# Will this change to a Trainium2 kernel pass its check?

The kernel runs 3 model parts in a row (nomic, lumina, bloom560) on the 8 cores of one Trainium2 chip. It is written with Tile and Bass and kept as a source tree under src/, which a build step joins into one file. The check builds it, runs it in the instruction-level simulator with the race detector on, and compares the outputs with a reference. The source before the change passes.

## The change

~~~diff
--- a/src/bloom560/chain.py
+++ b/src/bloom560/chain.py
@@ -14,6 +14,8 @@
         lambda: tokens.partial(env, block("down")),
         None,
         None,
+        None,
+        None,
         lambda: (tokens.finish(env), center(x(), x())),
         lambda: scale(G_A, B_A),
         None,
@@ -22,6 +24,7 @@
         None,
         lambda: attend.flip(env),
         lambda: attend.values(env),
+        None,
         None,
         None,
         project,
--- a/src/bloom560/norm.py
+++ b/src/bloom560/norm.py
@@ -22,8 +22,8 @@
     v, t = env.nc.vector, columns(env)
     s = feature_sum(env, sq)
     var, rstd, tmp = t[:, 0:B], t[:, B : 2 * B], t[:, 2 * B : 3 * B]
-    v.tensor_scalar(out=var, in0=s[:], scalar1=1.0 / D, scalar2=EPS, op0=ALU.mult, op1=ALU.add)
-    rsqrt(env, var, rstd, tmp)
+    v.tensor_copy(var, s[:])
+    rsqrt(env, rstd, var, 1.0 / D, EPS, tmp)
     v.tensor_tensor(out=c[:], in0=c[:], in1=over_features(rstd), op=ALU.mult)
     v.tensor_tensor(out=c[:], in0=c[:], in1=per_feature(env, gain), op=ALU.mult)
     v.tensor_tensor(out=h, in0=c[:], in1=per_feature(env, bias), op=ALU.add)
--- a/src/common/norms.py
+++ b/src/common/norms.py
@@ -6,8 +6,7 @@
         nc.vector.bn_stats(stats[:, 6 * i : 6 * i + 6], x[:, i * chunk : (i + 1) * chunk])
     nc.vector.bn_aggr(mv, stats[:, 0 : 6 * n].rearrange("p (n s) -> p n s", s=6))
 def inverse_std(env, rstd, var, tmp, eps):
-    env.nc.vector.tensor_scalar(out=var, in0=var, scalar1=eps, scalar2=None, op0=ALU.add)
-    rsqrt(env, var, rstd, tmp)
+    rsqrt(env, rstd, var, 1.0, eps, tmp)
 def standardize(env, out, x, mean, rstd):
     env.nc.vector.tensor_scalar(out=out, in0=x, scalar1=mean, scalar2=rstd, op0=ALU.subtract, op1=ALU.mult)
 def affine(env, out, x, mean, rstd, gain, bias):
--- a/src/common/rope.py
+++ b/src/common/rope.py
@@ -2,10 +2,10 @@
 def load_block(queue, cc, ss, cos, sin, at, n, row):
     for dst, src in ((cc[:, at : at + n, 0:32], cos), (ss[:, at : at + n, 32:64], sin)):
         queue.dma_start(out=dst, in_=src[row(n * 128), :].rearrange("(i p) c -> p i c", p=128))
-def finish_tables(env, cc, ss):
-    nc = env.nc
-    nc.vector.tensor_copy(cc[:, :, 32:64], cc[:, :, 0:32])
-    nc.vector.tensor_scalar(out=ss[:, :, 0:32], in0=ss[:, :, 32:64], scalar1=-1.0, scalar2=None, op0=ALU.mult)
+def finish_block(env, cc, ss, at, n):
+    v, i = env.nc.vector, slice(at, at + n)
+    v.tensor_copy(cc[:, i, 32:64], cc[:, i, 0:32])
+    v.tensor_scalar(out=ss[:, i, 0:32], in0=ss[:, i, 32:64], scalar1=-1.0, scalar2=None, op0=ALU.mult)
 def turn(engine, out, x, cc, ss, a, b):
     wide = [x.shape[0], x.shape[1], x.shape[2], 64]
     half = wide[:3] + [32]
--- a/src/common/rsqrt.py
+++ b/src/common/rsqrt.py
@@ -1,13 +1,16 @@
 from concourse import mybir
 from src.common.types import ALU
-GUESS = 0x5F3759DF
-def rsqrt(env, x, y, t):
+GUESS = 0x5F3759DF + 0x3FC00000 - (1 << 32)
+def rsqrt(env, y, var, factor, eps, t):
     v, i32 = env.nc.vector, mybir.dt.int32
-    v.tensor_scalar(out=y.bitcast(i32), in0=x.bitcast(i32), scalar1=1, scalar2=-1, op0=ALU.logical_shift_right, op1=ALU.bitwise_xor)
+    v.tensor_scalar(out=var, in0=var, scalar1=-0.5 * factor, scalar2=-0.5 * eps, op0=ALU.mult, op1=ALU.add)
+    v.tensor_scalar(out=y.bitcast(i32), in0=var.bitcast(i32), scalar1=1, scalar2=-1, op0=ALU.logical_shift_right, op1=ALU.bitwise_xor)
     v.tensor_scalar_add_int(y.bitcast(i32), y.bitcast(i32), GUESS + 1)
-    v.tensor_scalar(out=x, in0=x, scalar1=-0.5, scalar2=None, op0=ALU.mult)
     for _ in range(3):
-        v.tensor_tensor(out=t, in0=y, in1=y, op=ALU.mult)
-        v.tensor_tensor(out=t, in0=t, in1=x, op=ALU.mult)
+        if y.shape[1] == 1:
+            v.scalar_tensor_tensor(out=t, in0=y, scalar=y, in1=var, op0=ALU.mult, op1=ALU.mult)
+        else:
+            v.tensor_tensor(out=t, in0=y, in1=y, op=ALU.mult)
+            v.tensor_tensor(out=t, in0=t, in1=var, op=ALU.mult)
         v.scalar_tensor_tensor(out=y, in0=t, scalar=1.5, in1=y, op0=ALU.add, op1=ALU.mult)
 
--- a/src/lumina/ffn.py
+++ b/src/lumina/ffn.py
@@ -23,14 +23,20 @@
     order = [(k, j) for k in range(4) for j in range(3)] if b < BLOCKS - 1 else [(k, j) for j in range(3) for k in range(4)]
     for k, j in order:
         env.nc.tensor.matmul(y[:, j, :], lhsT=hidT[:, k, whose, :], rhs=w[:, k, j * 512 : (j + 1) * 512], start=k == 0, stop=k == 3)
-    flat = y[:].rearrange("p a b -> p (a b)")
+    v, flat, mod5 = env.nc.vector, y[:].rearrange("p a b -> p (a b)"), env.stream.take("l.mod5")
     if b == 0:
         pe.copy(env, "act", acc[:], flat)
     elif b < BLOCKS - 1:
-        env.nc.vector.tensor_tensor(out=acc[:], in0=acc[:], in1=flat, op=ALU.add)
+        v.tensor_tensor(out=acc[:], in0=acc[:], in1=flat, op=ALU.add)
+        if b == BLOCKS - 2:
+            v.tensor_tensor(out=acc[:], in0=acc[:], in1=mod5[:], op=ALU.mult)
+            if whose == OWN:
+                v.tensor_tensor(out=acc[:], in0=acc[:], in1=env.sb("l.x1")[:], op=ALU.add)
     elif whose == OTHER:
-        env.nc.vector.tensor_tensor(out=env.sb("l.give")[:], in0=acc[:], in1=flat, op=ALU.add)
-        env.exchange.swap(env.sb("l.got")[:], env.sb("l.give")[:])
+        give = env.sb("l.give")
+        v.tensor_tensor(out=give[:], in0=flat, in1=mod5[:], op=ALU.mult)
+        v.tensor_tensor(out=give[:], in0=give[:], in1=acc[:], op=ALU.add)
+        env.exchange.swap(env.sb("l.got")[:], give[:])
     return y
 def run(env, beside, prepare):
     last, both = BLOCKS - 1, slice(0, 2)
--- a/src/lumina/finish.py
+++ b/src/lumina/finish.py
@@ -2,10 +2,8 @@
 from src.lumina.config import D
 W = D // 3
 def prepare(env):
-    v, acc, mod5 = env.nc.vector, env.arena.one("l.acc", 0), env.stream.take("l.mod5")
-    v.tensor_tensor(out=acc[:], in0=acc[:], in1=env.sb("l.got")[:], op=ALU.add)
-    v.tensor_tensor(out=acc[:], in0=acc[:], in1=mod5[:], op=ALU.mult)
-    v.tensor_tensor(out=acc[:], in0=acc[:], in1=env.sb("l.x1")[:], op=ALU.add)
+    acc = env.arena.one("l.acc", 0)
+    env.nc.vector.tensor_tensor(out=acc[:], in0=acc[:], in1=env.sb("l.got")[:], op=ALU.add)
 def finish(env, ff, spare):
     v, y, acc, mod5 = env.nc.vector, env.sb("l.y"), env.arena.one("l.acc", 0), env.stream.take("l.mod5")
     for j in range(3):
--- a/src/lumina/mix.py
+++ b/src/lumina/mix.py
@@ -14,16 +14,17 @@
         pe.copy(env, "act" if a else "dve", s[0:n, :, a, :], t[:])
     env.exchange.scatter((env.sb("l.recv")[:], s[:], "R p S a c -> S p a R c"), quiet=True)
 def project(env, beside):
-    nc, r, wide = env.nc, env.sb("l.recv"), env.stream.take("l.wide")
+    nc, r, third, wide = env.nc, env.sb("l.recv"), env.sb("l.third"), env.stream.take("l.wide")
+    for h in range(2):
+        nc.sync.dma_start(out=third[64 * h : 64 * (h + 1)], in_=r[0:64, 1, h::2, :])
     y = env.ps(plan.PROJ, [P, 3, 512], F32, "l.proj")
-    for i in range(4):
-        w = env.stream.take(f"l.wo{i}")
-        for q in range(2):
-            for a, k in ((0, P), (1, 64)):
-                for j in range(3):
-                    first, last = i == q == a == 0, i == 3 and q == a == 1
-                    nc.tensor.matmul(y[:, j, :], lhsT=r[0:k, a, 2 * i + q, :], rhs=w[0:k, a, q, j * 512 : (j + 1) * 512], start=first, stop=last)
-        env.stream.done(f"l.wo{i}")
+    pieces = [r[:, 0, i, :] for i in range(8)] + [third[:, i, :] for i in range(4)]
+    for i, lhsT in enumerate(pieces):
+        w = env.stream.take(f"l.wo{i // 2}")
+        for j in range(3):
+            nc.tensor.matmul(y[:, j, :], lhsT=lhsT, rhs=w[:, i % 2, j * 512 : (j + 1) * 512], start=i == 0, stop=i == 11)
+        if i % 2:
+            env.stream.done(f"l.wo{i // 2}")
     x1, t, h = env.sb("l.x1"), env.arena.fresh("l.ln"), env.sb("l.h")
     nc.vector.tensor_tensor(out=t[:], in0=y[:].rearrange("p a b -> p (a b)"), in1=wide[:, 0, :], op=ALU.mult)
     x = env.sb("n.ym")[:].unsqueeze(1).to_broadcast([P, 2, D // 2])
--- a/src/lumina/plan.py
+++ b/src/lumina/plan.py
@@ -38,6 +38,7 @@
         Buffer("l.mix", [P, NT, HEADS * 64], BF, L_ATT, L_MIX),
         Buffer("l.send", [P, 8, 2, P], BF, L_ATT, L_MIX),
         Buffer("l.recv", [P, 2, 8, P], BF, L_ATT, L_MIX),
+        Buffer("l.third", [P, 4, P], BF, L_MIX, L_MIX),
         Buffer("l.x1", [P, D], F32, L_MIX, L_OUT),
         Buffer("l.h", [P, D], BF, L_MIX, L_MIX),
         Buffer("l.ln", [P, D], F32, L_MIX, L_MIX),
@@ -72,8 +73,10 @@
     wo = env.ins["lumina_w_o"].rearrange("(r q) c -> q r c", q=HEADS * 64)
     out = []
     for i in range(4):
-        two = slice(2 * i, 2 * i + 2)
-        out.append(Load(f"l.wo{i}", [P, 2, 2, D], BF, [(lambda t: t[:, 0], wo[0:P, two]), (lambda t: t[0:64, 1], wo[P:, two])]))
+        out.append(Load(f"l.wo{i}", [P, 2, D], BF, [(lambda t: t[:], wo[0:P, 2 * i : 2 * i + 2])]))
+    for i in range(2):
+        parts = [(lambda t, h=h: t[64 * h : 64 * (h + 1)], wo[P:, 4 * i + h : 4 * i + 4 : 2]) for h in range(2)]
+        out.append(Load(f"l.wo{4 + i}", [P, 2, D], BF, parts))
     mods = env.nc.dram_tensor("l_mods", [MODS * KC, P], BF)
     flat = mods[:, :].rearrange("(m c) p -> m (c p)", m=MODS)
     wide = [(lambda t, m=m: t[:, m - 2, :], flat[m, :].partition_broadcast(P)) for m in range(2, 5)]
--- a/src/lumina/qkv.py
+++ b/src/lumina/qkv.py
@@ -20,8 +20,7 @@
     v, n, s = env.nc.vector, GROUP * 2 * HEADS, columns(env)
     var, rstd, tmp = s[:, 0:n], columns(env)[:, 0:n], s[:, n : 2 * n]
     v.reduce_sum(out=var, in_=sq.rearrange("p i a h e -> p (i a h) e"), axis=AX.X)
-    v.tensor_scalar(out=var, in0=var, scalar1=1.0 / 64, scalar2=EPS, op0=ALU.mult, op1=ALU.add)
-    rsqrt(env, var, rstd, tmp)
+    rsqrt(env, rstd, var, 1.0 / 64, EPS, tmp)
     return rstd
 def turn(env, att, i, raw, rstd):
     v, x = env.nc.vector, raw.rearrange("p i a h e -> p (i a) h e")
--- a/src/nomic/load.py
+++ b/src/nomic/load.py
@@ -19,8 +19,10 @@
     for at, n, row in row_blocks(env, 2):
         nc.sync.dma_start(out=xin[:, at : at + n, :], in_=ins["nomic_x"][row(n * P), :].rearrange("(i p) c -> p i c", p=P))
     for at, n, row in row_blocks(env, 1):
-        rope.load_block(nc.gpsimd, env.sb("n.cc"), env.sb("n.ss"), ins["nomic_cos"], ins["nomic_sin"], at, n, row)
-    rope.finish_tables(env, env.sb("n.cc"), env.sb("n.ss"))
+        rope.load_block(nc.scalar, env.sb("n.cc"), env.sb("n.ss"), ins["nomic_cos"], ins["nomic_sin"], at, n, row)
+def tables(env, own):
+    for at, n, _ in row_blocks(env, 1)[0 if own else 2 :][:2]:
+        rope.finish_block(env, env.sb("n.cc"), env.sb("n.ss"), at, n)
 def start_rows(env):
     q, x, xm, xx = env.nc.gpsimd, env.ins["nomic_x"], env.sb("n.xmain"), env.sb("n.xextra")
     w = D // segments.PARTS
--- a/src/nomic/qkv.py
+++ b/src/nomic/qkv.py
@@ -26,6 +26,8 @@
             load.flip_x(env, i + 1)
         if i < NR:
             tile(env, att, i)
+            if i % NT == 0:
+                load.tables(env, own=i == 0)
             turn(env, att, i)
         j = i - 2
         if 0 <= j < NT:
--- a/src/schedule.py
+++ b/src/schedule.py
@@ -34,8 +34,9 @@
         buffers = consts.buffers(LAST) + small.buffers(LAST) + segments.buffers(LAST) + attention.shared(HEADS, nconfig.ROWS, lconfig.ROWS, L_ATT) + [Buffer("ring", [P, RING // 2], BF, 0, LAST)]
         buffers += nplan.buffers() + lplan.buffers(LAST) + bplan.buffers()
         env.arena = Arena(stack, env.tc, buffers, LIMIT)
-        env.pid = env.nc.partition_id()
-        env.consts = Consts(env)
+        with env.tc.manual_schedule(engines={mybir.EngineType.Pool}):
+            env.pid = env.nc.partition_id()
+            env.consts = Consts(env)
         attention.clear(env)
         env.exchange = Exchange(env)
         ins = env.ins
@@ -97,9 +98,8 @@
     env.stream.allow("l.wide", "l.mod5")
     lmix.send(env)
     cache.tables(env)
-    for b in range(16):
-        cache.flip_keys(env, b)
-    lmix.project(env, lambda: pe.warm(env, lplan.WARM, 26, "l.warm"))
+    pe.warm(env, lplan.WARM, 26, "l.warm")
+    lmix.project(env, lambda: [cache.flip_keys(env, b) for b in range(16)])
     tokens.send(env)
     feed_forward(env)
 def feed_forward(env):
~~~

## Review

The diff alters rsqrt's signature, the rope tables, the lumina projection, the Pool start-up and chain slots. The new GUESS is negative, and added to the inverted shifted bits of a negative float it leaves the int32 range, so overflow behaviour matters. Where is tensor_scalar_add_int defined, and where are logical_shift_right and wrapping handled?

~~~text
$ grep -rnE 'tensor_scalar_add_int|logical_shift_right|wrap(s|ping|around)|saturat' lib/concourse
(library or docs, not printed)
~~~

The library marks tensor_scalar_add_int at bass.py:1246 as an exact add that wraps at the width of in0, so overflow alone does no harm. Which scalar immediates does bass.py accept there, negative ones included?

~~~text
$ cat -n lib/concourse/bass.py | sed -n '1244,1310p'
(library or docs, not printed)
~~~

For an int32 operand, the int add reduces an int immediate modulo 2^32. Open hazards: sign of the shift, pid on the scalar queue, Pool order, the l.third copy, scaled l.acc. The rope tables moved from gpsimd to the scalar queue and their finishing was split by row_blocks: which blocks does nomic/load.py return, and which does the new tables() select?

~~~text
$ cat -n src/nomic/load.py | sed -n '1,60p'
1	import concourse.bass as bass
2	from src.common import pe, rope, segments
3	from src.common.types import BF, CORES, P
4	from src.nomic import plan
5	from src.nomic.config import D, FIRST, KC, NR
6	def row_blocks(env, split):
7	    half = env.pid % 2
8	    other = (env.pid + 1) % 2
9	    out = []
10	    for at, h in ((0, half), (5, other)):
11	        n = 4 // split
12	        out += [(at + i * n, n, lambda n, h=h, i=i: bass.ds(h * 512 + FIRST + i * n, n)) for i in range(split)]
13	        out.append((at + 4, 1, lambda n, h=h: bass.ds(h * 128, n)))
14	    return out
15	def start(env):
16	    nc, ins, w, xin = env.nc, env.ins, env.sb("n.wqkv"), env.sb("n.xin")
17	    for i, name in enumerate(("k", "v", "q")):
18	        nc.scalar.dma_start(out=w[:, :, i * 192 : (i + 1) * 192], in_=ins[f"nomic_w_{name}"].rearrange("(k p) c -> p k c", p=P))
19	    for at, n, row in row_blocks(env, 2):
20	        nc.sync.dma_start(out=xin[:, at : at + n, :], in_=ins["nomic_x"][row(n * P), :].rearrange("(i p) c -> p i c", p=P))
21	    for at, n, row in row_blocks(env, 1):
22	        rope.load_block(nc.gpsimd, env.sb("n.cc"), env.sb("n.ss"), ins["nomic_cos"], ins["nomic_sin"], at, n, row)
23	    rope.finish_tables(env, env.sb("n.cc"), env.sb("n.ss"))
24	def start_rows(env):
25	    q, x, xm, xx = env.nc.gpsimd, env.ins["nomic_x"], env.sb("n.xmain"), env.sb("n.xextra")
26	    w = D // segments.PARTS
27	    for h in range(2):
28	        q.dma_start(out=xm[64 * h : 64 * h + 64, :], in_=x[bass.ds(env.pid * 64 + FIRST + 512 * h, 64), :])
29	        for j in range(segments.PARTS):
30	            at = segments.ROWS * j + 16 * h
31	            q.dma_start(out=xx[at : at + 16, :], in_=x[bass.ds(env.pid * 16 + 128 * h, 16), j * w : (j + 1) * w])
32	    for i, name in enumerate(("g_a", "b_a", "g_m", "b_m")):
33	        v = env.ins["nomic_" + name]
34	        q.dma_start(out=env.sb("n.vec")[:, i, :], in_=v[:].partition_broadcast(P))
35	        for j in range(segments.PARTS):
36	            at = segments.ROWS * j
37	            q.dma_start(out=env.sb("n.vecx")[at : at + 32, i, :], in_=v[j * w : (j + 1) * w].partition_broadcast(32))
38	def flip_x(env, i):
39	    t = env.ps(plan.XT, [P, KC, P], BF, "n.xt")
40	    for k in range(KC):
41	        pe.transpose(env, t[:, k, :], env.sb("n.xin")[:, i, k * P : (k + 1) * P])
42	    pe.copy(env, "dve" if i % 2 else "act", env.sb("n.xT")[:, :, i * P : (i + 1) * P], t[:])
~~~

Row blocks (0,4),(4,1),(5,4),(9,1) split into own and other pairs. In nomic/qkv.py, which tile i reads which rows of the rope tables, and could a turn come before the second tables() pass at i equal to NT?

~~~text
$ cat -n src/nomic/qkv.py | sed -n '1,80p'
1	from src.common import pe, rope
2	from src.common.types import F32, P
3	from src.nomic import load, plan
4	from src.nomic.config import HEADS, KC, NR, NT
5	def tile(env, att, i):
6	    nc, xT, w = env.nc, env.sb("n.xT"), env.sb("n.wqkv")
7	    ps = env.ps(plan.QKV, [P, 2, 512], F32, "n.qkv")
8	    kv, q = ps[:, 0, 0:384], ps[:, 1, 0:192]
9	    xt = [xT[:, k, i * P : (i + 1) * P] for k in range(KC)]
10	    pe.accumulate(env, kv, [(xt[k], w[:, k, 0:384]) for k in range(KC)])
11	    if i < NT:
12	        pe.accumulate(env, q, [(xt[k], w[:, k, 384:576]) for k in range(KC)])
13	    pe.copy(env, "act", att.kv[:, i, :, 0:64], kv.rearrange("p (h e) -> p h e", e=64))
14	    if i < NT:
15	        pe.copy(env, "act", att.qn[:, i, :, 0:64], q.rearrange("p (h e) -> p h e", e=64))
16	def turn(env, att, i):
17	    cc, ss = env.sb("n.cc")[:, i : i + 1, :], env.sb("n.ss")[:, i : i + 1, :]
18	    for x in (att.kv[:, i, 0:HEADS, 0:64], att.qn[:, i, :, 0:64] if i < NT else None):
19	        if x is not None:
20	            a, b = (env.arena.next("n.rope")[:].unsqueeze(1) for _ in range(2))
21	            rope.turn(env.nc.vector, x.unsqueeze(1), x.unsqueeze(1), cc, ss, a, b)
22	def run(env, att):
23	    load.flip_x(env, 0)
24	    for i in range(NR + 2):
25	        if i + 1 < NR:
26	            load.flip_x(env, i + 1)
27	        if i < NR:
28	            tile(env, att, i)
29	            turn(env, att, i)
30	        j = i - 2
31	        if 0 <= j < NT:
32	            att.flip_queries(j, 1)
33	        if j >= 0 and j % 2:
34	            att.flip_keys(j - 1, 2)
~~~

In lumina/mix.py, what is the layout of l.recv, who reads or writes it, and what stands around the projection?

~~~text
$ cat -n src/lumina/mix.py | sed -n '1,60p'
1	from src.common import norms, pe
2	from src.common.small import columns
3	from src.common.types import ALU, BF, F32, P
4	from src.lumina import plan
5	from src.lumina.config import D, EPS, HEADS, KC, NT
6	def send(env):
7	    mix, s = env.sb("l.mix"), env.sb("l.send")
8	    env.nc.gpsimd.memset(s[64:P, :, 1, :], 0.0)
9	    for a, (lo, hi) in enumerate(((0, 128), (128, HEADS * 64))):
10	        n = hi - lo
11	        t = env.ps(plan.MIXT, [n, NT, P], BF, "l.mixt")
12	        for i in range(NT):
13	            pe.transpose(env, t[:, i, :], mix[:, i, lo:hi])
14	        pe.copy(env, "act" if a else "dve", s[0:n, :, a, :], t[:])
15	    env.exchange.scatter((env.sb("l.recv")[:], s[:], "R p S a c -> S p a R c"), quiet=True)
16	def project(env, beside):
17	    nc, r, wide = env.nc, env.sb("l.recv"), env.stream.take("l.wide")
18	    y = env.ps(plan.PROJ, [P, 3, 512], F32, "l.proj")
19	    for i in range(4):
20	        w = env.stream.take(f"l.wo{i}")
21	        for q in range(2):
22	            for a, k in ((0, P), (1, 64)):
23	                for j in range(3):
24	                    first, last = i == q == a == 0, i == 3 and q == a == 1
25	                    nc.tensor.matmul(y[:, j, :], lhsT=r[0:k, a, 2 * i + q, :], rhs=w[0:k, a, q, j * 512 : (j + 1) * 512], start=first, stop=last)
26	        env.stream.done(f"l.wo{i}")
27	    x1, t, h = env.sb("l.x1"), env.arena.fresh("l.ln"), env.sb("l.h")
28	    nc.vector.tensor_tensor(out=t[:], in0=y[:].rearrange("p a b -> p (a b)"), in1=wide[:, 0, :], op=ALU.mult)
29	    x = env.sb("n.ym")[:].unsqueeze(1).to_broadcast([P, 2, D // 2])
30	    nc.vector.tensor_tensor(out=x1[:].rearrange("p (a b) -> p a b", a=2), in0=t[:].rearrange("p (a b) -> p a b", a=2), in1=x, op=ALU.add)
31	    c = columns(env)
32	    norms.moments(env, c[:, 24:26], c[:, 0:18], x1[:], 512)
33	    norms.inverse_std(env, c[:, 26:27], c[:, 25:26], c[:, 27:28], EPS)
34	    nc.scalar.copy(t[:], x1[:])
35	    norms.affine(env, h[:], t[:], c[:, 24:25], c[:, 26:27], wide[:, 2, :], wide[:, 1, :])
36	    beside()
37	    for i in range(2):
38	        ps = env.ps(plan.ROWT, [P, KC // 2, P], BF, "l.rowt")
39	        for k in range(KC // 2):
40	            at = (i * KC // 2 + k) * P
41	            pe.transpose(env, ps[:, k, :], h[:, at : at + P])
42	        pe.copy(env, "act" if i else "dve", env.sb("l.hT")[:, 0, i * KC // 2 : (i + 1) * KC // 2, :], ps[:])
43	    env.exchange.swap(env.sb("l.hT")[:, 1], env.sb("l.hT")[:, 0])
~~~

In lumina/plan.py, which loads and buffer lifetimes surround l.wo, l.recv and l.mod5?

~~~text
$ cat -n src/lumina/plan.py | sed -n '1,80p'
1	import concourse.bass as bass
2	from src.common import attention
3	from src.common.arena import Buffer
4	from src.common.stages import L_ATT, L_FFN, L_MIX, L_OUT, L_QKV, N_FFN, N_LOAD, N_MIX, N_OUT
5	from src.common.stream import Load
6	from src.common.types import BF, F32, P
7	from src.lumina.config import BLOCK, BLOCKS, D, HEADS, HIDDEN, KC, KZ, MODS, NR, NT
8	COND, MOD, BIAS, WIDE, WARM = (7, 1, 1), (0, 1, 1), (4, 2, 1), (6, 1, 1), (5, 1, 1)
9	QKV, TR0 = (0, 2, 2), (6, 1, 2)
10	ATT = {"s0": ((0, 1, 3), (3, 1, 3)), "s": ((0, 1, 1), (1, 1, 1)), "st": (2, 2, 2), "pv": (6, 2, 1), "tr": (0, 1, 1), "tr0": TR0}
11	MIXT = (6, 1, 2)
12	PROJ, ROWT = (0, 3, 1), (3, 1, 2)
13	GATE, UP, DOWN = (0, 1, 1), (1, 1, 1), (2, 3, 1)
14	def buffers(last):
15	    w = 3 * HEADS * 64
16	    return attention.buffers("l.", NT, NR, HEADS, L_QKV, L_ATT) + [
17	        Buffer("l.cond", [P, 64], BF, N_LOAD, N_MIX),
18	        Buffer("l.rows", [KC, 2, P], BF, N_LOAD, N_MIX),
19	        Buffer("l.mod", [P, 9], F32, N_LOAD, N_MIX),
20	        Buffer("l.modall", [P, 8, 9], F32, N_LOAD, L_FFN),
21	        Buffer("l.identf", [P, P], F32, N_LOAD, L_MIX),
22	        Buffer("l.mod0", [P, KC], BF, N_MIX, L_QKV),
23	        Buffer("l.modrows", [MODS * KC, P], BF, N_FFN, N_FFN),
24	        Buffer("l.modf", [P, MODS * KC], F32, N_MIX, N_FFN),
25	        Buffer("l.wide", [P, 3, D], BF, L_MIX, L_MIX),
26	        Buffer("l.mod5", [P, D], BF, L_MIX, L_OUT),
27	        Buffer("l.wf", [P, KZ, w], BF, N_MIX, L_QKV),
28	        Buffer("l.brow", [1, w], BF, N_MIX, L_QKV),
29	        Buffer("l.fold", [P, w], BF, N_MIX, N_FFN, copies=2),
30	        Buffer("l.angles", [P, 2, NR, 32], BF, N_LOAD, N_FFN),
31	        Buffer("l.gains", [P, 2, 64], BF, N_LOAD, N_FFN),
32	        Buffer("l.cc", [P, NR, 2, 64], BF, N_MIX, L_QKV),
33	        Buffer("l.ss", [P, NR, 2, 64], BF, N_MIX, L_QKV),
34	        Buffer("l.z", [P, 8, KZ, P], BF, N_OUT, L_QKV),
35	        Buffer("l.raw", [P, 2, 2, HEADS, 64], BF, L_QKV, L_QKV, copies=2),
36	        Buffer("l.sq", [P, 2, 2, HEADS, 64], BF, L_QKV, L_QKV, copies=2),
37	        Buffer("l.rope", [P, 4, HEADS, 64], BF, L_QKV, L_QKV, copies=2),
38	        Buffer("l.mix", [P, NT, HEADS * 64], BF, L_ATT, L_MIX),
39	        Buffer("l.send", [P, 8, 2, P], BF, L_ATT, L_MIX),
40	        Buffer("l.recv", [P, 2, 8, P], BF, L_ATT, L_MIX),
41	        Buffer("l.x1", [P, D], F32, L_MIX, L_OUT),
42	        Buffer("l.h", [P, D], BF, L_MIX, L_MIX),
43	        Buffer("l.ln", [P, D], F32, L_MIX, L_MIX),
44	        Buffer("l.lnf", [P, D // 3], F32, L_OUT, L_OUT, copies=2),
45	        Buffer("l.hT", [P, 2, KC, P], BF, L_ATT, L_FFN),
46	        Buffer("l.hidT", [P, BLOCK // P, 2, P], BF, L_FFN, L_FFN, copies=2),
47	        Buffer("l.th", [P, 2, 2, P], BF, L_FFN, L_FFN, copies=2),
48	        Buffer("l.tmp", [P, 2, 2, P], F32, L_FFN, L_FFN, copies=2),
49	        Buffer("l.acc", [P, D], F32, L_FFN, L_OUT, copies=2),
50	        Buffer("l.give", [P, D], BF, L_FFN, L_OUT),
51	        Buffer("l.got", [P, D], BF, L_ATT, L_OUT),
52	        Buffer("l.y", [P, D], BF, L_OUT, last),
53	    ]
54	def chunks(w, row, n):
55	    return w[row : row + n * P, :].rearrange("(k p) c -> p k c", p=P)
56	def early_loads(ins):
57	    mod = ins["lumina_w_mod"]
58	    out = [Load(f"l.wmod{i}", [P, 2, 9 * P], BF, [(lambda t: t[:], chunks(mod, 2 * i * P, 2))]) for i in range(KC // 2)]
59	    parts = []
60	    for i, n in enumerate(("k", "q", "v")):
61	        parts.append((lambda t, i=i: t[:, :, i * 192 : (i + 1) * 192], chunks(ins["lumina_w_" + n], 0, KC)))
62	    return out + [Load("l.wqkv", [P, KC, 3 * HEADS * 64], BF, parts)]
63	def block_loads(env, i):
64	    at = (env.pid % 2) * (HIDDEN // 2) + ((env.pid // 2 + i) % BLOCKS) * BLOCK
65	    out = []
66	    for n in ("gate", "up"):
67	        src = env.ins["lumina_w_" + n][:, bass.ds(at, BLOCK)].rearrange("(k p) c -> p k c", p=P)
68	        out.append(Load(f"l.{n}{i}", [P, KC, BLOCK], BF, [(lambda t: t[:], src)]))
69	    src = env.ins["lumina_w_down"][bass.ds(at, BLOCK), :].rearrange("(k p) c -> p k c", p=P)
70	    return out + [Load(f"l.down{i}", [P, 4, D], BF, [(lambda t: t[:], src)])]
71	def loads(env, cache, beside):
72	    wo = env.ins["lumina_w_o"].rearrange("(r q) c -> q r c", q=HEADS * 64)
73	    out = []
74	    for i in range(4):
75	        two = slice(2 * i, 2 * i + 2)
76	        out.append(Load(f"l.wo{i}", [P, 2, 2, D], BF, [(lambda t: t[:, 0], wo[0:P, two]), (lambda t: t[0:64, 1], wo[P:, two])]))
77	    mods = env.nc.dram_tensor("l_mods", [MODS * KC, P], BF)
78	    flat = mods[:, :].rearrange("(m c) p -> m (c p)", m=MODS)
79	    wide = [(lambda t, m=m: t[:, m - 2, :], flat[m, :].partition_broadcast(P)) for m in range(2, 5)]
80	    wide = [Load("l.wide", [P, 3, D], BF, wide, buffer="l.wide"), Load("l.mod5", [P, D], BF, [(lambda t: t[:], flat[5, :].partition_broadcast(P))], buffer="l.mod5")]
~~~

In schedule.py, how is the whole kernel ordered, and where does partition_id stand?

~~~text
$ cat -n src/schedule.py | sed -n '1,80p'
1	from contextlib import ExitStack
2	from concourse import mybir
3	from concourse.masks import make_identity
4	from src.bloom560 import cache, chain, tokens
5	from src.bloom560 import plan as bplan
6	from src.common import attention, consts, pe, segments, small
7	from src.common.arena import Arena, Buffer
8	from src.common.consts import Consts
9	from src.common.exchange import Exchange
10	from src.common.stages import L_ATT, LAST
11	from src.common.stream import Stream
12	from src.common.types import BF, P
13	from src.lumina import config as lconfig
14	from src.lumina import ffn as lffn
15	from src.lumina import finish as lfinish
16	from src.lumina import fold, modulate
17	from src.lumina import mix as lmix
18	from src.lumina import plan as lplan
19	from src.lumina import qkv as lqkv
20	from src.nomic import config as nconfig
21	from src.nomic import ffn as nffn
22	from src.nomic import finish as nfinish
23	from src.nomic import load as nload
24	from src.nomic import mix as nmix
25	from src.nomic import plan as nplan
26	from src.nomic import qkv as nqkv
27	from src.nomic import rows
28	from src.nomic.config import HEADS, NR, NT
29	LIMIT = 206 * 1024
30	BY_HAND = {mybir.EngineType.PE, mybir.EngineType.DVE, mybir.EngineType.Activation}
31	RING = 96 * 1024
32	def run(env):
33	    with ExitStack() as stack:
34	        buffers = consts.buffers(LAST) + small.buffers(LAST) + segments.buffers(LAST) + attention.shared(HEADS, nconfig.ROWS, lconfig.ROWS, L_ATT) + [Buffer("ring", [P, RING // 2], BF, 0, LAST)]
35	        buffers += nplan.buffers() + lplan.buffers(LAST) + bplan.buffers()
36	        env.arena = Arena(stack, env.tc, buffers, LIMIT)
37	        env.pid = env.nc.partition_id()
38	        env.consts = Consts(env)
39	        attention.clear(env)
40	        env.exchange = Exchange(env)
41	        ins = env.ins
42	        att = attention.Attention(env, "n.", NT, NR, HEADS, nplan.ATT, env.sb("n.mix"), NT)
43	        nload.start(env)
44	        segments.start(env)
45	        modulate.start(env)
46	        nload.start_rows(env)
47	        fold.tables_start(env)
48	        make_identity(env.nc, env.sb("l.identf")[:])
49	        env.mods, rest = lplan.loads(env, bplan.cache_loads(ins), bplan.loads(ins))
50	        loads = lplan.early_loads(ins) + nplan.loads(ins) + rest
51	        env.stream = Stream(env, loads, "ring")
52	        env.stream.pump()
53	        with env.tc.manual_schedule(engines=BY_HAND):
54	            nomic(env, att)
55	            lumina(env)
56	def nomic(env, att):
57	    pe.warm(env, nplan.WARM, 12, "n.warm")
58	    nqkv.run(env, att)
59	    modulate.condition(env)
60	    att.run()
61	    nmix.send(env)
62	    modulate.own_part(env)
63	    fold.tables(env)
64	    fold.prepare(env)
65	    for c in range(lconfig.KZ):
66	        fold.weights(env, c)
67	    pe.warm(env, nplan.WARM, 12, "n.warm")
68	    nmix.project(env, lambda: beside_norm(env))
69	    for b in range(nffn.BLOCKS):
70	        nffn.up(env, b)
71	        beside_nomic(env, b)
72	    rows.main_norm(env, nffn.down(env), env.sb("n.hm")[:], env.sb("n.ym")[:], 2)
73	    nfinish.hand_over(env, lconfig.EPS, env.sb("l.z"))
74	    for q in range(1, 4):
75	        nffn.up_extra(env, q)
76	    y = nffn.down_extra(env)
77	    pe.warm(env, nplan.WARM, 14, "n.warm")
78	    rows.extra_norm(env, y[:], env.sb("n.hx")[:], env.sb("n.yx")[:], 2)
79	def beside_norm(env):
80	    fold.bias(env)
~~~

In common/exchange.py, what orders the readers of a received buffer such as l.recv, and does that cover a DMA on the sync queue as a reader?

~~~text
$ cat -n src/common/exchange.py | sed -n '1,80p'
1	from concourse import mybir
2	from concourse.libnrt import PhysicalAddress, get_dma_mask_from_physical, logical_to_physical_core_id
3	from concourse.replica_groups import get_hbm_peer
4	from src.common.types import CORES, EVERYONE
5	POOL = [mybir.EngineType.Pool]
6	ARMS = 256
7	def core_of(arm, rank):
8	    logical = arm.logical - arm.logical % CORES + rank
9	    to = PhysicalAddress.from_phys(logical_to_physical_core_id(logical, arm.node_id_4, trn_type="TRN2"))
10	    return to, get_dma_mask_from_physical(arm.pa.phys, to.phys)
11	class Exchange:
12	    def __init__(self, env):
13	        self.env, self.tc, self.serial = env, env.tc, 0
14	    def _quiet(self, tile, quiet):
15	        if quiet:
16	            self.env.stream.hold_next(tile)
17	    def _open(self, outs, stream):
18	        return self.tc.collective(replica_groups=EVERYONE, shared_outs=outs, sems=1, stream=stream)
19	    def _send(self, moves, how, stream=None, quiet=False):
20	        outs = [d for d, _, _ in moves]
21	        self._quiet(outs[0], quiet)
22	        with self._open(outs, stream) as cc:
23	            total = 0
24	            for dst, src, pattern in moves:
25	                total += cc.remote_dma_broadcast_einops(dst, src, remote_sem=cc.sems[0], **{how: pattern})
26	            cc.wait_inc(cc.sems[0], total, acquire=outs)
27	    def gather(self, *moves, **how):
28	        self._send(moves, "repeat", **how)
29	    def scatter(self, *moves, **how):
30	        self._send(moves, "rearrange", **how)
31	    def _alone(self):
32	        self.serial += 1
33	        return f"alone{self.serial}"
34	    def swap(self, dst, src, quiet=False):
35	        self._quiet(dst, quiet)
36	        with self._open([dst], self._alone()) as cc:
37	            for arm in self.tc.SwitchCoreId(POOL, n=ARMS // 2):
38	                peer = get_hbm_peer(arm.pa)
39	                cc.remote_dma(
40	                    dst, src, remote_sem=cc.sems[0], pid=peer.peer_pid, routing_id=peer.peer_routing_id, dma_engine_mask=peer.peer_dma_mask
41	                )
42	            cc.wait_inc(cc.sems[0], 16, acquire=[dst])
43	    def to_first(self, slots, src):
44	        whole = [s for s in slots]
45	        with self._open(whole, self._alone()) as cc:
46	            for arm in self.tc.SwitchCoreId(POOL, n=ARMS):
47	                rank = arm.logical % CORES
48	                first, mask = core_of(arm, 0)
49	                cc.remote_dma(slots[rank], src, remote_sem=cc.sems[0], pid=first.pnc, routing_id=first.rid, dma_engine_mask=mask)
50	                if rank == 0:
51	                    masks = [get_dma_mask_from_physical(core_of(arm, r)[0].phys, first.phys) for r in range(CORES)]
52	                    cc.wait_inc(cc.sems[0], sum(m.bit_count() for m in masks), acquire=whole)
~~~

l.recv is named in acquire= of the wait_inc at exchange.py:26. In lumina/ffn.py, which acc does each half use, in which block order, and when is the OTHER half of the last block computed?

~~~text
$ cat -n src/lumina/ffn.py | sed -n '1,70p'
1	from src.common import glu, pe
2	from src.common.types import ALU, BF, F32, P
3	from src.lumina import plan
4	from src.lumina.config import BLOCKS, D, KC
5	OWN, OTHER = 0, 1
6	def product(env, b, half, rows, name, role):
7	    w, hT = env.stream.take(f"l.{name}{b}"), env.sb("l.hT")
8	    t = env.ps(role, [P, 2, rows.stop - rows.start, P], F32, f"l.{name}")
9	    for j in range(2):
10	        at = (2 * half + j) * P
11	        pe.accumulate(env, t[:, j], [(w[:, k, at : at + P], hT[:, rows, k, :]) for k in range(KC)])
12	    return t
13	def hidden(env, b, half, rows, hidT, beside):
14	    gate = product(env, b, half, rows, "gate", plan.GATE)
15	    beside()
16	    up = product(env, b, half, rows, "up", plan.UP)
17	    n = rows.stop - rows.start
18	    th, tmp = (env.arena.next(x)[:, :, 0:n] for x in ("l.th", "l.tmp"))
19	    glu.gated(env, hidT[:, 2 * half : 2 * half + 2, rows], gate[:], up[:], th, tmp)
20	    beside()
21	def down(env, b, hidT, whose):
22	    w, y, acc = env.stream.take(f"l.down{b}"), env.ps(plan.DOWN, [P, 3, 512], F32, "l.down"), env.arena.one("l.acc", whose)
23	    order = [(k, j) for k in range(4) for j in range(3)] if b < BLOCKS - 1 else [(k, j) for j in range(3) for k in range(4)]
24	    for k, j in order:
25	        env.nc.tensor.matmul(y[:, j, :], lhsT=hidT[:, k, whose, :], rhs=w[:, k, j * 512 : (j + 1) * 512], start=k == 0, stop=k == 3)
26	    flat = y[:].rearrange("p a b -> p (a b)")
27	    if b == 0:
28	        pe.copy(env, "act", acc[:], flat)
29	    elif b < BLOCKS - 1:
30	        env.nc.vector.tensor_tensor(out=acc[:], in0=acc[:], in1=flat, op=ALU.add)
31	    elif whose == OTHER:
32	        env.nc.vector.tensor_tensor(out=env.sb("l.give")[:], in0=acc[:], in1=flat, op=ALU.add)
33	        env.exchange.swap(env.sb("l.got")[:], env.sb("l.give")[:])
34	    return y
35	def run(env, beside, prepare):
36	    last, both = BLOCKS - 1, slice(0, 2)
37	    older = None
38	    for b in range(BLOCKS):
39	        hidT = env.arena.next("l.hidT")
40	        for half in range(2):
41	            hidden(env, b, half, both if b < last else slice(OTHER, OTHER + 1), hidT, beside)
42	            if b:
43	                down(env, b - 1, older, (OTHER, OWN)[half])
44	                beside()
45	        if 0 < b < last:
46	            env.stream.done(f"l.gate{b}")
47	            env.stream.done(f"l.up{b}")
48	        if b > 1:
49	            env.stream.done(f"l.down{b - 1}")
50	        older = hidT
51	    down(env, last, older, OTHER)
52	    beside()
53	    for half in range(2):
54	        hidden(env, last, half, slice(OWN, OWN + 1), older, beside)
55	    prepare()
56	    return down(env, last, older, OWN)
~~~

In lumina/finish.py, does finish add the last own block scaled by mod5 onto acc only once, as the moved scaling needs?

~~~text
$ cat -n src/lumina/finish.py | sed -n '1,40p'
1	from src.common.types import ALU, CORES
2	from src.lumina.config import D
3	W = D // 3
4	def prepare(env):
5	    v, acc, mod5 = env.nc.vector, env.arena.one("l.acc", 0), env.stream.take("l.mod5")
6	    v.tensor_tensor(out=acc[:], in0=acc[:], in1=env.sb("l.got")[:], op=ALU.add)
7	    v.tensor_tensor(out=acc[:], in0=acc[:], in1=mod5[:], op=ALU.mult)
8	    v.tensor_tensor(out=acc[:], in0=acc[:], in1=env.sb("l.x1")[:], op=ALU.add)
9	def finish(env, ff, spare):
10	    v, y, acc, mod5 = env.nc.vector, env.sb("l.y"), env.arena.one("l.acc", 0), env.stream.take("l.mod5")
11	    for j in range(3):
12	        cols, t = slice(j * W, (j + 1) * W), env.arena.next("l.lnf")
13	        v.tensor_tensor(out=t[:], in0=ff[:, j, :], in1=mod5[:, cols], op=ALU.mult)
14	        v.tensor_tensor(out=y[:, cols], in0=t[:], in1=acc[:, cols], op=ALU.add)
15	        a = spare[j]
16	        env.exchange.to_first([a[:, r, :] for r in range(CORES)], y[:, cols])
17	        for h in range(2):
18	            out = env.outs[1][512 * h : 512 * (h + 1), cols].rearrange("(o j) c -> j o c", j=64)
19	            env.nc.sync.dma_start(out=out, in_=a[64 * h : 64 * h + 64])
~~~

In bloom560/plan.py, which loads ride beside the blocks, and which buffers and banks does the plan give?

~~~text
$ cat -n src/bloom560/plan.py | sed -n '1,80p'
1	from src.bloom560.config import B, C, HEADS, HIDDEN, KC, PAST, ROWS, VECS
2	from src.common.arena import Buffer
3	from src.common.stages import L_ATT, L_FFN, L_MIX, L_OUT
4	from src.common.stream import Load
5	from src.common.types import BF, F32, P
6	VEC, KFLIP = (6, 1, 1), (6, 1, 2)
7	XT, GATE, UP, DOWN, SUM, QKV = (7, 1, 1), (6, 1, 1), (7, 1, 1), (6, 1, 1), (6, 1, 1), (7, 1, 1)
8	SCORE, NEW, PT, PV, WIDE, OUT, YT = (6, 1, 1), (7, 1, 1), (7, 1, 1), (6, 1, 1), (7, 1, 1), (7, 1, 1), (7, 1, 1)
9	def buffers():
10	    wide = [P, KC, B]
11	    return [
12	        Buffer("b.k", [P, B, HEADS, C, 64], BF, L_ATT, L_OUT),
13	        Buffer("b.v", [P, B, HEADS, C, 64], BF, L_ATT, L_OUT),
14	        Buffer("b.rows", [VECS, P], BF, L_ATT, L_FFN),
15	        Buffer("b.vec", [P, VECS], F32, L_ATT, L_OUT),
16	        Buffer("b.slope", [ROWS, 1], BF, L_ATT, L_FFN),
17	        Buffer("b.alibi", [ROWS, PAST], F32, L_ATT, L_FFN),
18	        Buffer("b.sel", [ROWS, P], BF, L_ATT, L_FFN),
19	        Buffer("b.stack", [ROWS, B], BF, L_ATT, L_FFN),
20	        Buffer("b.qz", [P, B, ROWS], BF, L_ATT, L_FFN),
21	        Buffer("b.pz", [P, ROWS], BF, L_ATT, L_FFN),
22	        Buffer("b.msg", [P, 192], BF, L_MIX, L_FFN),
23	        Buffer("b.msgs", [P, 8, 192], BF, L_MIX, L_FFN),
24	        Buffer("b.x1own", [P, KC * B], F32, L_MIX, L_FFN),
25	        Buffer("b.x1s", [P, 8, KC * B], F32, L_MIX, L_FFN),
26	        Buffer("b.lhid", [P, 4, B], BF, L_FFN, L_FFN),
27	        Buffer("b.x", wide, BF, L_FFN, L_OUT),
28	        Buffer("b.f32", wide, F32, L_FFN, L_OUT, copies=6),
29	        Buffer("b.x1", wide, F32, L_FFN, L_OUT),
30	        Buffer("b.sq", wide, BF, L_FFN, L_OUT, copies=3),
31	        Buffer("b.h", wide, BF, L_FFN, L_OUT),
32	        Buffer("b.qkv", [P, 3, B], F32, L_FFN, L_FFN),
33	        Buffer("b.s", [ROWS, PAST + 1], F32, L_FFN, L_FFN, copies=2),
34	        Buffer("b.p", [ROWS, PAST + 1], BF, L_FFN, L_FFN),
35	        Buffer("b.pT", [P, C, ROWS], BF, L_FFN, L_FFN),
36	        Buffer("b.d", [ROWS, B], BF, L_FFN, L_FFN),
37	        Buffer("b.mix", [P, B], BF, L_FFN, L_FFN),
38	        Buffer("b.mixall", [P, 8, B], BF, L_FFN, L_FFN),
39	        Buffer("b.hid", [P, HIDDEN // P, B], BF, L_FFN, L_OUT),
40	        Buffer("b.part", wide, F32, L_FFN, L_OUT),
41	        Buffer("b.parts", [P, 8, KC * B], F32, L_FFN, L_OUT),
42	        Buffer("b.y", wide, BF, L_FFN, L_OUT),
43	        Buffer("b.out", [B, KC, P], BF, L_FFN, L_OUT),
44	    ]
45	def rows_of(w):
46	    return w.rearrange("(k p) c -> p k c", p=P)
47	def cache_loads(ins):
48	    out = []
49	    for n in "kv":
50	        src = ins[f"bloom560_{n}_past"].rearrange("b h (p c) e -> p b h (c e)", c=C)
51	        parts = [(lambda t, h=h: t[:, :, h].rearrange("p b c e -> p b (c e)"), src[:, :, h]) for h in range(HEADS)]
52	        out.append(Load(f"b.{n}", [P, B, HEADS, C, 64], BF, parts, buffer=f"b.{n}"))
53	    return out
54	def loads(ins):
55	    parts = [(lambda t, i=i: t[:, :, i * P : (i + 1) * P], rows_of(ins[f"bloom560_w_{n}"])) for i, n in enumerate("qkv")]
56	    wqkv = Load("b.wqkv", [P, KC, 3 * P], BF, parts)
57	    wo = [Load(f"b.wo{i}", [P, 4, KC * P], BF, [(lambda t: t[:], rows_of(ins["bloom560_w_o"])[:, 4 * i : 4 * i + 4])]) for i in range(2)]
58	    up = Load("b.up", [P, KC, HIDDEN], BF, [(lambda t: t[:], rows_of(ins["bloom560_w_up"]))])
59	    down = Load("b.down", [P, HIDDEN // P, KC * P], BF, [(lambda t: t[:], rows_of(ins["bloom560_w_down"]))])
60	    return [(2, wqkv), (3, wo[0]), (3, wo[1]), (4, up), (4, down)]
~~~

In bloom560/cache.py, which PSUM banks and tiles does flip_keys use, now that it runs inside project after the matmuls?

~~~text
$ cat -n src/bloom560/cache.py | sed -n '1,70p'
1	from concourse import mybir
2	from src.bloom560 import plan
3	from src.bloom560.config import B, C, HEADS, PAST, ROWS, VECS
4	from src.common import pe
5	from src.common.types import ALU, BF, P
6	ROW_VECS = ("g_a", "b_a", "b_o", "g_m", "b_m", "b_down", "b_q", "b_k", "b_v", "b_up")
7	def start(env):
8	    rows, at = env.sb("b.rows"), 0
9	    for n in ROW_VECS:
10	        v = env.ins["bloom560_" + n]
11	        k = v.shape[0] // P
12	        env.nc.gpsimd.dma_start(out=rows[at : at + k, :], in_=v.rearrange("(k p) -> k p", p=P))
13	        at += k
14	    assert at == VECS
15	    s = env.sb("b.slope")
16	    for h in range(2):
17	        env.nc.gpsimd.dma_start(out=s[B * h : B * (h + 1), :], in_=env.ins["bloom560_slope"][h : h + 1].partition_broadcast(B))
18	def tables(env):
19	    nc = env.nc
20	    t = env.ps(plan.VEC, [P, VECS], BF, "b.vect")
21	    pe.transpose(env, t[:], env.sb("b.rows")[:])
22	    pe.copy(env, "dve", env.sb("b.vec")[:], t[:])
23	    dist, sel, stack, ident = env.sb("b.alibi"), env.sb("b.sel"), env.sb("b.stack"), env.consts.ident
24	    nc.gpsimd.iota(dist[:].bitcast(mybir.dt.int32), pattern=[[1, C], [C, P]], base=-PAST, channel_multiplier=0)
25	    nc.vector.tensor_copy(dist[:], dist[:].bitcast(mybir.dt.int32))
26	    nc.vector.tensor_scalar(out=dist[:], in0=dist[:], scalar1=env.sb("b.slope")[:], scalar2=None, op0=ALU.mult)
27	    nc.gpsimd.memset(sel[:], 1.0)
28	    for h, (base, step) in enumerate(((B - 1, -1), (-B, 1))):
29	        cols = sel[:, h * 64 : (h + 1) * 64]
30	        nc.gpsimd.affine_select(out=cols, in_=cols, compare_op=ALU.is_ge, fill=0.0, base=base, pattern=[[0, 64]], channel_multiplier=step)
31	    nc.vector.tensor_tensor(out=stack[:], in0=ident[0:ROWS, 0:B], in1=ident[0:ROWS, B:ROWS], op=ALU.add)
32	    nc.gpsimd.memset(env.sb("b.qz")[:], 0.0)
33	    nc.gpsimd.memset(env.sb("b.pz")[:], 0.0)
34	def keys(env, b):
35	    return env.stream.take("b.k")[:, b].rearrange("p h c e -> p (h c e)").rearrange("p (c k) -> p c k", c=C)
36	def flip_keys(env, b):
37	    t = env.ps(plan.KFLIP, [P, C, P], BF, "b.kflip")
38	    for c in range(C):
39	        for h in range(HEADS):
40	            pe.transpose(env, t[h * 64 : (h + 1) * 64, c, :], env.stream.take("b.k")[:, b, h, c, :])
41	    pe.copy(env, "act" if b % 2 else "dve", keys(env, b), t[:])
42	def spare(env):
43	    k, v = (env.stream.take(n)[:].rearrange("p b h c e -> p (b h c e)") for n in ("b.k", "b.v"))
44	    return [x.rearrange("p (o c) -> p o c", o=8) for x in (k[:, 0:4096], k[:, 4096:8192], v[:, 0:4096])]
~~~

Cache and wide loads own their buffers; KFLIP takes banks 6 and 7 against PROJ 0-2 and ROWT 3-4. The shift of a negative int32 stays open, and the scalar queue's use of pid is likely sound but not closed. The other checked hazards come out ordered, and the scaled l.acc equal in value up to small bf16 rounding. What does the check give?

## Verdict

1. rsqrt now seeds from bits of -x/2. With a logical shift these give b/2 + 0x3FC00000, which the new GUESS cancels; bass.py:1267 reduces an int immediate modulo 2^32 for this int32 operand. Signed shift treatment stays the heaviest open risk, likely logical.
2. Rope blocks (0,4),(4,1) and (5,4),(9,1) are finished at i=0 and i=5, before turn reads them. The scalar queue's pid and the manual Pool scope are open, likely sound.
3. l.third: slot 2i+s, half h, holds rank 4i+2s+h, matching l.wo4 and l.wo5. Its sync DMA reads the l.recv tile acquired at exchange.py:26, so Tile likely orders it.
4. flip_keys uses banks 6 and 7; PROJ has 0-2, ROWT 3-4. b.k, b.v and l.wide own their buffers.
5. Scaling distributes: own acc*mod5+x1 plus got plus last*mod5; give is acc*mod5+last*mod5, with small bf16 rounding.
6. l.third adds 1K; packing was not computed, likely fits.

Forecast: passes.

## The check

~~~text
tile_stack_nomic_lumina_bloom560.py: 43 modules, 1572 lines
Relative error of output 0 in the simulator: 3.608e-03
Relative error of output 1 in the simulator: 4.296e-03
Relative error of output 2 in the simulator: 5.831e-03
1 passed
~~~

## What the pass rests on

The check passed with relative errors 3.608e-03, 4.296e-03 and 5.831e-03, which does not show why. The finishing of n.cc and n.ss ahead of each turn is a candidate guard. Does rope.turn read columns 32 to 63 of cc and columns 0 to 31 of ss, which finish_block writes?

~~~text
$ cat -n src/common/rope.py | sed -n '1,30p'
1	from src.common.types import ALU
2	def load_block(queue, cc, ss, cos, sin, at, n, row):
3	    for dst, src in ((cc[:, at : at + n, 0:32], cos), (ss[:, at : at + n, 32:64], sin)):
4	        queue.dma_start(out=dst, in_=src[row(n * 128), :].rearrange("(i p) c -> p i c", p=128))
5	def finish_block(env, cc, ss, at, n):
6	    v, i = env.nc.vector, slice(at, at + n)
7	    v.tensor_copy(cc[:, i, 32:64], cc[:, i, 0:32])
8	    v.tensor_scalar(out=ss[:, i, 0:32], in0=ss[:, i, 32:64], scalar1=-1.0, scalar2=None, op0=ALU.mult)
9	def turn(engine, out, x, cc, ss, a, b):
10	    wide = [x.shape[0], x.shape[1], x.shape[2], 64]
11	    half = wide[:3] + [32]
12	    cc, ss = cc.unsqueeze(2), ss.unsqueeze(2)
13	    engine.tensor_tensor(out=a, in0=x, in1=cc.to_broadcast(wide), op=ALU.mult)
14	    engine.tensor_tensor(out=b[:, :, :, 0:32], in0=x[:, :, :, 32:64], in1=ss[:, :, :, 0:32].to_broadcast(half), op=ALU.mult)
15	    engine.tensor_tensor(out=b[:, :, :, 32:64], in0=x[:, :, :, 0:32], in1=ss[:, :, :, 32:64].to_broadcast(half), op=ALU.mult)
16	    engine.tensor_tensor(out=out, in0=a, in1=b, op=ALU.add)
~~~

How do the lines of nomic/qkv.py that call tables and turn now stand?

~~~text
$ cat -n src/nomic/qkv.py | sed -n '22,38p'
22	def run(env, att):
23	    load.flip_x(env, 0)
24	    for i in range(NR + 2):
25	        if i + 1 < NR:
26	            load.flip_x(env, i + 1)
27	        if i < NR:
28	            tile(env, att, i)
29	            if i % NT == 0:
30	                load.tables(env, own=i == 0)
31	            turn(env, att, i)
32	        j = i - 2
33	        if 0 <= j < NT:
34	            att.flip_queries(j, 1)
35	        if j >= 0 and j % 2:
36	            att.flip_keys(j - 1, 2)
~~~

rope.turn does read all 64 columns of cc at rope.py:13 and columns 0 to 31 of ss at rope.py:14, both finished by finish_block. In nomic/qkv.py, tables stands at line 30 and turn at line 31. Does the kernel fail when these two calls change places?

The call of load.tables before turn at nomic/qkv.py:29-31 guards the upper half of n.cc and the lower half of n.ss, which no DMA fills: load_block writes columns 0 to 31 of cc and 32 to 63 of ss. The vector engine is scheduled by hand there, so program order decides. With turn first, the multiplications of rope.py:13 and rope.py:14 at i=0 and i=5 read bytes that finish_block has not yet written, and the run should stop on a bad read.

~~~diff
--- a/src/nomic/qkv.py
+++ b/src/nomic/qkv.py
@@ -26,9 +26,9 @@
             load.flip_x(env, i + 1)
         if i < NR:
             tile(env, att, i)
+            turn(env, att, i)
             if i % NT == 0:
                 load.tables(env, own=i == 0)
-            turn(env, att, i)
         j = i - 2
         if 0 <= j < NT:
             att.flip_queries(j, 1)
~~~

Bad read: the simulator should report an uninitialized read of n.cc, columns 32 to 63, by the vector engine's tensor_tensor at rope.py:13 during the turn of i=0, before outputs are compared.

~~~text
tile_stack_nomic_lumina_bloom560.py: 43 modules, 1572 lines
E   concourse.bass_interp.WorkerFailure: Worker process crashed during simulation: 1 (exit code 1), 2 (exit code 1), 3 (exit code 1), 4 (exit code 1), 5 (exit code 1), 6 (exit code 1), 7 (exit code 1), 8 (exit code 1)
E   Worker 1 raised RuntimeError: Attempt to read data for sbuf tensor n_cc_12_140 (id: 17) accessed memory that's partially uninitialized [len(self.mem_ids) = 350]
E   caused by RuntimeError: in instruction I-318: OpDebugInfo(OpDebugInfoData { op_name: None, tensorizer_id: None, filename: Some("tile_stack_nomic_lumina_bloom560.py"), lineno: Some(1108), bass_funcname: Some("common_rope__turn"), kernel_name: Some("test_tile_stack_nomic_lumina_bloom560:timed_kernel"), 
E   (The other workers' errors are in this exception's `raised`, and on stderr.)
1 failed
~~~

## Why

The changed kernel passed. In src/nomic/qkv.py, load.tables runs before turn at i=0 and i=5, for table blocks 0 to 4 and 5 to 9. There rope.finish_block writes columns 32 to 63 of n.cc and columns 0 to 31 of n.ss, which load_block's DMAs do not fill and rope.turn reads. With the two calls exchanged, worker 1 stopped in common_rope__turn on a partially uninitialized read of n_cc. The runs do not isolate the shift in rsqrt, the l.third copy, the ring placement, the scaled l.acc, the later chain slots or the manual Pool scope. In these runs the kernel held where both column halves of a rope table block were written before the turn that reads that block, and failed where turn came first.

Read before the verdict: lib/concourse/bass.py:1244-1310, src/nomic/load.py:1-60, src/nomic/qkv.py:1-80, src/lumina/mix.py:1-60, src/lumina/plan.py:1-80, src/schedule.py:1-80, src/common/exchange.py:1-80, src/lumina/ffn.py:1-70, src/lumina/finish.py:1-40, src/bloom560/plan.py:1-80, src/bloom560/cache.py:1-70.
